# Will this change to a Trainium2 kernel pass its check?

The kernel runs 3 model parts in a row (ast, sdxl, stablelm) on the 8 cores of one Trainium2 chip. It is written with Tile and Bass and kept as a source tree under src/, which a build step joins into one file. The check builds it, runs it in the instruction-level simulator with the race detector on, and compares the outputs with a reference. The source before the change passes.

## The change

~~~diff
--- a/src/ast/layer.py
+++ b/src/ast/layer.py
@@ -4,7 +4,7 @@
 from src.common.attend import attend
 from src.common.consts import clear_qk, zero_row
 from src.common.dims import CORES, OWN
-def run(k, p, fillers, sdxl):
+def run(k, p, fillers, constants, sdxl):
     nc = k.nc
     clear_qk(k, p.Q, p.K, p.V)
     loaded = k.loaded("x", nc.vector)
@@ -15,7 +15,7 @@
         x = p.x_in if i == 0 else p.x
         qkv(k, p, i, x, [(x[:, a:z], tally, mark) for a, z, tally, mark in pieces], fillers.pop(0))
         p.ones = zero_row(k, p.Q)
-        attend(k, p, HEADS, window=26)
+        attend(k, p, HEADS, window=30, filler=constants if i == 0 else None)
         if i == 1:
             sdxl.load_wide(k, ("b_o",))
         pieces = out(k, p, i)
--- a/src/ast/plan.py
+++ b/src/ast/plan.py
@@ -7,7 +7,7 @@
 COLUMN_KEYS = ("g_a", "b_a", "b_q", "b_k", "g_m", "b_m", "b_up")
 WIDE_KEYS = ("b_v", "b_o", "b_down")
 def columns(k):
-    parts = [((key, i), k.ins[f"ast_{key}"][i, :]) for i in range(LAYERS) for key in COLUMN_KEYS]
+    parts = [(key, k.ins[f"ast_{key}"].rearrange("l n -> (l n)")) for key in COLUMN_KEYS]
     return Columns(k, "ast", KEPT + KEPT_PLAN["cols"][0], parts, SHARED + SHARED_PLAN["scratch"][0])
 def weights(k):
     out = []
--- a/src/common/arena.py
+++ b/src/common/arena.py
@@ -18,15 +18,15 @@
     recs=(27520, 64),
     onehot=(27584, 1024),
     nmc=(28608, 64),
-    nmcT=(28672, 576),
-    kvc=(29248, 832),
-    lm_tables=(30080, 512),
-    lm_cos=(30592, 672),
-    lm_sin=(31264, 672),
-    lm_masks=(31936, 512),
-    idle=(32448, 1024),
+    nmcT=(28672, 1152),
+    kvc=(29824, 832),
+    lm_tables=(30656, 512),
+    lm_cos=(31168, 672),
+    lm_sin=(31840, 672),
+    lm_masks=(32512, 512),
+    idle=(33024, 1024),
 )
-KEPT_BYTES = 33472
+KEPT_BYTES = 34048
 SHARED = KEPT + KEPT_BYTES
 SHARED_PLAN = dict(
     qT=(0, 1920),
@@ -45,7 +45,8 @@
     Vc=(35840, 3840),
     mem=(62208, 4096),
     memT=(51968, 4096),
-    PTc=(23296, 3840),
+    q2=(18688, 3840),
+    PTc=(22528, 3840),
     mix_tok=(27904, 2560),
     hT_all=(6400, 15360),
     sdxl_part=(21760, 15360),
--- a/src/common/attend.py
+++ b/src/common/attend.py
@@ -1,16 +1,18 @@
 from src.common.dims import ACTF, ALU, AXIS, BF16, HEAD, P, SCALE, UNIT
 from src.common.heads import mix_plan
 V_COLS = HEAD + 2
-def attend(k, p, heads, window):
+def attend(k, p, heads, window, filler=None):
     ex, nc = k.exchange, k.nc
     att = Attention(k, heads, p)
     k.stream.window(window, p.got["v"])
     def after_unit(u):
         k.dve.wait(nc.gpsimd, k.dve.at)
         ex.send("mix", mix_plan(heads, u, p.mixT, p.mix_in))
-    ready_qk = p.got["k"] + [p.got["q"], (k.pool, p.ones), (k.act, k.act.at)]
+    ready_qk = [p.got["k"], p.got["q"], (k.pool, p.ones), (k.act, k.act.at)]
     ex.sent("mix").wait(nc.vector, ex.sent("mix").at)
-    k.warm(14, k.arena.banks[7])
+    if filler:
+        filler()
+    k.warm(10, k.arena.banks[7])
     att.run(ready_qk, [p.got["v"]], after_unit)
     p.got["mix"] = ex.got("mix", 8 * heads.slots)
     nc.scalar.preload_act_table(ACTF.Gelu_apprx_tanh)
@@ -30,11 +32,12 @@
             tally.wait(nc.tensor, mark)
         last = len(self.h.units) - 1
         steps = [(u, tb, half) for u in range(last + 1) for tb in range(3) for half in range(2)]
-        def scores(n):
+        def scores(n, warm=0):
             for s in steps[:n]:
                 self.score(*s)
+                self.k.warm(warm, self.a_bank)
             del steps[:n]
-        scores(8)
+        scores(8, warm=1)
         self.row(0)
         lag = None
         for u in range(last + 1):
--- a/src/common/consts.py
+++ b/src/common/consts.py
@@ -12,9 +12,10 @@
 class Columns:
     def __init__(self, k, name, offset, parts, rows_at):
         self.k, self.name, self.parts, self.first = k, f"{name}_cols", parts, {}
-        total = 0
+        total, self.layer_cols = 0, {}
         for key, src in parts:
             self.first[key] = total
+            self.layer_cols[key] = src.shape[-1] // P // 2
             total += src.shape[-1] // P
         assert total <= P
         self.total = total
@@ -37,7 +38,8 @@
         for eng in (nc.vector, nc.scalar):
             k.dve.wait(eng, m)
     def get(self, key, start=0, n=1):
-        at = self.first[key] + start
+        key, layer = key if isinstance(key, tuple) else (key, 0)
+        at = self.first[key] + layer * self.layer_cols[key] + start
         return self.cols[:, at : at + n]
 def clear_qk(k, Q, K, V):
     nc = k.nc
--- a/src/common/core.py
+++ b/src/common/core.py
@@ -21,6 +21,8 @@
         self.idle_mark = self.dve.at
     def warm(self, n, bank):
         nc = self.nc
+        if not n:
+            return
         self.dve.wait(nc.tensor, self.idle_mark)
         bank.claim(nc.tensor)
         for _ in range(n):
--- a/src/common/qkv.py
+++ b/src/common/qkv.py
@@ -10,10 +10,6 @@
     for name, out, mine in (("k", p.kT, banks[0:2]), ("q", p.qT, banks[2:4])):
         channel_blocks(k, s, name, out, mine)
         plan = k_plan(s.heads, p.kT, p.K) if name == "k" else q_plan(s.heads, p.qT, p.Q)
-        if name == "k":
-            k.exchange.send(name, plan, ends=lambda d: f"k{d}")
-            p.got[name] = [k.exchange.got(f"k{d}", 1) for d in range(8)]
-            continue
         k.exchange.send(name, plan)
         p.got[name] = k.exchange.got(name, 8)
     for n, (entry, col, at, cols) in enumerate(s.pieces):
--- a/src/schedule.py
+++ b/src/schedule.py
@@ -25,7 +25,9 @@
     with section(k, "ast"):
         k.stream.add(stream_order(k, a, s, q))
         a.cols.load()
-        k.stream.window(31)
+        k.stream.window(2)
+        k.loaded("ast_cols", nc.sync)
+        k.stream.window(30)
         s.cols.load()
         q.cols.load()
         q.load_angles(k)
@@ -39,17 +41,18 @@
             memory.values(k, s)
         def warm():
             k.warm(8, k.arena.banks[5])
-        pieces = ast.run(k, a, [warm, warm, lambda: memory.turn(k, s), keys_values], s)
+        def constants():
+            s.cols.turn(k.arena.banks[5])
+            lm_plan.constants(k, q, *k.arena.banks[4:6])
+        pieces = ast.run(k, a, [warm, warm, lambda: memory.turn(k, s), keys_values], constants, s)
         ast.gather(k, a, y0_all)
         memory.send(k, s)
         s.load_wide(k, ("b_co", "b_down"))
     with section(k, "sdxl_attention", apart=(y0_all,)):
-        s.cols.turn(k.arena.banks[5])
         pieces = sdxl.attention(k, s, a.y0, pieces, a.x_mark)
         hand_over(k, y0_all, "y0", ranks=(0,))
     store(tc, outs[0], y0_all)
     with section(k, "sdxl"):
-        lm_plan.constants(k, q, *k.arena.banks[4:6])
         pieces = sdxl.rest(k, s, pieces)
     with section(k, "lm_heads", apart=(y1_all,)):
         lm.heads(k, q, pieces)
--- a/src/sdxl/cross_attention.py
+++ b/src/sdxl/cross_attention.py
@@ -1,93 +1,96 @@
 from src.common.dims import ACTF, ALU, AXIS, BF16, HEAD, OWN, P, SCALE
 from src.common.norm import layer_norm
-from src.common.qkv import Split, channel_blocks
+from src.common.proj import block_T
 from src.common.residual import project
-from src.sdxl.config import CHUNKS, EPS, HEADS, MEM, PIECES, WIDTH
-PARTS = ((0, 4), (4, 4), (8, 2))
-def sides(n):
-    return ((0, slice(0, HEAD), slice(0, n)), (1, slice(HEAD, P), slice(4, 4 + n)))
+from src.sdxl.config import CHUNKS, EPS, MEM, PIECES
+GROUPS = ((0, 4), (4, 4), (8, 2))
+V_COLS = HEAD + 1
 def queries(k, p, pieces):
-    cols = p.cols
+    nc, cols = k.nc, p.cols
     sources = [(p.x[:, a:z], tally, mark) for a, z, tally, mark in pieces]
     g, b = (lambda c: cols.get("g_c", c)), (lambda c: cols.get("b_c", c))
-    for tally, mark in layer_norm(k, p.x, sources, EPS, CHUNKS, g, b, k.arena.banks[6:8], on_act=3, filler=lambda: k.warm(8, k.arena.banks[5])):
-        tally.wait(k.nc.tensor, mark)
-    split = Split("sdxl", HEADS, CHUNKS, blocks=(("0", 5), ("1", 5)), pieces=PIECES)
-    k.exchange.sent("q").wait(k.nc.vector, k.exchange.sent("q").at)
-    channel_blocks(k, split, "cq", p.qT, k.arena.banks[0:2])
+    warm = lambda: k.warm(8, k.arena.banks[5])
+    for tally, mark in layer_norm(k, p.x, sources, EPS, CHUNKS, g, b, k.arena.banks[6:8], on_act=3, filler=warm):
+        tally.wait(nc.tensor, mark)
+    for half, bank in enumerate(k.arena.banks[0:2]):
+        w = k.stream.use(f"sdxl_cq{half}")
+        bank.claim(nc.tensor)
+        for j in range(5):
+            ins = block_T(k, bank.ap[:, j * OWN : (j + 1) * OWN], w, j * P, k.norm.hT, CHUNKS)
+        m = k.pe.tick(ins)
+        k.stream.release(f"sdxl_cq{half}", m)
+        k.pe.wait(nc.vector, m)
+        src = bank.ap[:, : 5 * OWN].rearrange("p (j n) -> p j n", j=5)
+        for side, rows in enumerate((slice(0, HEAD), slice(HEAD, P))):
+            k.dve.tick(nc.vector.tensor_copy(p.q2[rows, 5 * half : 5 * half + 5, side, :], src[rows]))
+        bank.give(k.dve)
     k.norm.hT_free = [(k.pe, k.pe.at)]
+    k.dve.wait(nc.tensor, k.dve.at)
 def scores(k, p, n):
     nc = k.nc
-    first, count = PARTS[n]
-    for side, rows, cols in sides(count):
-        bank = k.arena.banks[2 * (n % 2) + side]
-        bank.claim(nc.tensor)
-        for j in range(count):
-            out = bank.ap[:OWN, j * MEM : (j + 1) * MEM]
-            ins = nc.tensor.matmul(out, lhsT=p.qT[rows, first + j, :], rhs=p.KTc[rows, first + j, :], start=True, stop=True)
-        k.pe.wait(nc.vector, k.pe.tick(ins))
-        src = bank.ap[:OWN, : count * MEM].rearrange("t (j m) -> t j m", j=count)
-        k.dve.tick(nc.vector.tensor_reduce(p.nmc[:, n, cols], src, axis=AXIS.X, op=ALU.max, negate=True))
-        bank.give(k.dve)
+    bank = k.arena.banks[n % 2]
+    bank.claim(nc.tensor)
+    for j in range(4):
+        pair, side = 2 * n + j // 2, j % 2
+        ins = nc.tensor.matmul(bank.ap[:OWN, j * MEM : (j + 1) * MEM], lhsT=p.q2[:, pair, side, :], rhs=p.KTc[:, pair, :], start=True, stop=True)
+    k.pe.wait(nc.vector, k.pe.tick(ins))
+    src = bank.ap[:OWN].rearrange("t (j m) -> t j m", j=4)
+    k.dve.tick(nc.vector.tensor_reduce(p.nmc[:, 4 * n : 4 * n + 4], src, axis=AXIS.X, op=ALU.max, negate=True))
+    bank.give(k.dve)
     return k.dve.at
-def maxima(k, p, n, mark):
-    nc = k.nc
-    bank = k.arena.banks[7]
+def maxima(k, p, g, mark):
+    nc, bank = k.nc, k.arena.banks[7]
+    first, count = GROUPS[g]
     k.dve.wait(nc.tensor, mark)
     bank.claim(nc.tensor)
-    count = PARTS[n][1]
-    for _, rows, cols in sides(count):
-        out = bank.ap.bitcast(BF16)[rows.start : rows.start + count, :OWN]
-        ins = nc.tensor.transpose(out, p.nmc[:, n, cols], k.ident[:OWN, :OWN])
+    out = bank.ap.bitcast(BF16)[:count, : 2 * OWN]
+    for side in range(2):
+        src = p.nmc[:, 2 * first + side : 2 * (first + count) : 2]
+        ins = nc.tensor.transpose(out[:, side * OWN : (side + 1) * OWN], src, k.ident[:OWN, :OWN])
     k.pe.wait(nc.scalar, k.pe.tick(ins))
-    for _, rows, _ in sides(count):
-        part = slice(rows.start, rows.start + count)
-        k.act.tick(nc.scalar.copy(p.nmcT[part, n, :], bank.ap.bitcast(BF16)[part, :OWN]))
+    k.act.tick(nc.scalar.copy(p.nmcT[:count, g, :], out))
     bank.give(k.act)
     return k.act.at
-def probs(k, p, n, mark):
+def probs(k, p, g, mark):
     nc = k.nc
-    first, count = PARTS[n]
+    first, count = GROUPS[g]
     k.act.wait(nc.tensor, mark)
-    for side, rows, _ in sides(count):
-        bank = k.arena.banks[4 + side]
+    marks = []
+    for half in range(count // 2):
+        bank = k.arena.banks[2 + half]
         bank.claim(nc.tensor)
-        pick = slice(rows.start, rows.start + count)
-        for j in range(count):
-            out = bank.ap[:, j * OWN : (j + 1) * OWN]
-            nc.tensor.matmul(out, lhsT=p.KTc[rows, first + j, :], rhs=p.qT[rows, first + j, :], start=True, stop=False)
-            ins = nc.tensor.matmul(out, lhsT=p.onehot[pick, j, :], rhs=p.nmcT[pick, n, :], start=False, stop=True)
+        for j in range(2):
+            pair = first + 2 * half + j
+            out = bank.ap[:, j * 2 * OWN : (j + 1) * 2 * OWN]
+            nc.tensor.matmul(out, lhsT=p.KTc[:, pair, :], rhs=p.q2[:, pair].rearrange("p s n -> p (s n)"), start=True, stop=False)
+            ins = nc.tensor.matmul(out, lhsT=p.onehot[:, pair - first, :], rhs=p.nmcT[:, g, :], start=False, stop=True)
         k.pe.wait(nc.scalar, k.pe.tick(ins))
-        dst = p.PTc[:, 2 * first + side * count : 2 * first + (side + 1) * count, :]
-        src = bank.ap[:, : count * OWN].rearrange("r (j t) -> r j t", j=count)
-        k.act.tick(nc.scalar.activation(dst, src, ACTF.Exp, scale=SCALE))
+        dst = p.PTc[:, 2 * first + 4 * half : 2 * first + 4 * half + 4, :].rearrange("p h n -> p (h n)")
+        marks.append(k.act.tick(nc.scalar.activation(dst, bank.ap[:, : 4 * OWN], ACTF.Exp, scale=SCALE)))
         bank.give(k.act)
-    return k.act.at
-def values(k, p, n, mark):
+    return marks
+def values(k, p, g, marks):
     nc = k.nc
-    first, count = PARTS[n]
-    k.act.wait(nc.tensor, mark)
-    width = HEAD + 1
-    for side, _, _ in sides(count):
-        bank = k.arena.banks[2 * (n % 2) + side]
+    first, count = GROUPS[g]
+    for half in range(count // 2):
+        bank = k.arena.banks[4 + half]
+        k.act.wait(nc.tensor, marks[half])
         bank.claim(nc.tensor)
-        for j in range(count):
-            probs = p.PTc[:, 2 * first + side * count + j, :]
-            v = p.Vc[:, 2 * (first + j) + side, :width]
-            ins = nc.tensor.matmul(bank.ap[:OWN, j * width : (j + 1) * width], lhsT=probs, rhs=v, start=True, stop=True)
+        heads = slice(2 * first + 4 * half, 2 * first + 4 * half + 4)
+        for j in range(4):
+            h = heads.start + j
+            ins = nc.tensor.matmul(bank.ap[:OWN, j * V_COLS : (j + 1) * V_COLS], lhsT=p.PTc[:, h, :], rhs=p.Vc[:, h, :V_COLS], start=True, stop=True)
         k.pe.wait(nc.vector, k.pe.tick(ins))
-        src = bank.ap[:OWN, : count * width].rearrange("t (j e) -> t j e", j=count)
-        heads = slice(2 * first + side, 2 * (first + count), 2)
+        src = bank.ap[:OWN, : 4 * V_COLS].rearrange("t (j e) -> t j e", j=4)
         rec = p.rec[:, heads]
         k.dve.wait(nc.vector, k.dve.tick(nc.vector.reciprocal(rec, src[:, :, HEAD])))
-        wide = rec.unsqueeze(2).to_broadcast([OWN, count, HEAD])
+        wide = rec.unsqueeze(2).to_broadcast([OWN, 4, HEAD])
         k.dve.tick(nc.vector.tensor_tensor(p.mix_tok[:, heads, :], src[:, :, :HEAD], wide, op=ALU.mult))
         bank.give(k.dve)
     return k.dve.at
-def turn(k, p, n, mark):
-    nc = k.nc
-    first, count = PARTS[n]
-    bank = k.arena.banks[6]
+def turn(k, p, g, mark):
+    nc, bank = k.nc, k.arena.banks[6]
+    first, count = GROUPS[g]
     k.dve.wait(nc.tensor, mark)
     bank.claim(nc.tensor)
     out = bank.ap.bitcast(BF16)
@@ -100,27 +103,28 @@
     bank.give(k.act)
 def cross(k, p, pieces):
     nc = k.nc
+    k.pool.wait(nc.tensor, k.pool.at)
     queries(k, p, pieces)
-    k.loaded("sdxl_b_co", nc.vector)
-    xb_mark = k.dve.tick(nc.vector.tensor_tensor(p.xb[:], p.x[:], p.wide_of("b_co"), op=ALU.add))
-    k.dve.wait(nc.tensor, k.dve.at)
     tally, mark = p.got["memory"]
     tally.wait(nc.tensor, mark)
     k.exchange.sent("mix").wait(nc.vector, k.exchange.sent("mix").at)
     k.pe.wait(nc.scalar, k.pe.at)
-    marks = [scores(k, p, 0), scores(k, p, 1)]
-    rows = [maxima(k, p, 0, marks[0])]
+    marks = [scores(k, p, n) for n in range(4)]
+    rows = [maxima(k, p, 0, marks[1])]
+    marks.append(scores(k, p, 4))
     done = [probs(k, p, 0, rows[0])]
-    rows.append(maxima(k, p, 1, marks[1]))
-    marks.append(scores(k, p, 2))
+    rows.append(maxima(k, p, 1, marks[3]))
+    rows.append(maxima(k, p, 2, marks[4]))
     done.append(probs(k, p, 1, rows[1]))
-    rows.append(maxima(k, p, 2, marks[2]))
     m = values(k, p, 0, done[0])
     done.append(probs(k, p, 2, rows[2]))
     turn(k, p, 0, m)
     m = values(k, p, 1, done[1])
     turn(k, p, 1, m)
-    turn(k, p, 2, values(k, p, 2, done[2]))
+    m = values(k, p, 2, done[2])
+    k.loaded("sdxl_b_co", nc.vector)
+    xb_mark = k.dve.tick(nc.vector.tensor_tensor(p.xb[:], p.x[:], p.wide_of("b_co"), op=ALU.add))
+    turn(k, p, 2, m)
     k.act.wait(nc.tensor, k.act.at)
     return project(k, p, "sdxl_co", p.mix_in, CHUNKS, PIECES, k.arena.banks[0:4], xb_mark)
 
--- a/src/sdxl/layer.py
+++ b/src/sdxl/layer.py
@@ -1,6 +1,7 @@
 from src.common.attend import attend
 from src.common.consts import zero_row
 from src.common.dims import CORES, OWN
+from src.sdxl import memory
 from src.sdxl.config import HEADS
 from src.sdxl.cross_attention import cross
 from src.sdxl.mlp import mlp
@@ -10,6 +11,7 @@
     qkv(k, p, y0, pieces)
     p.ones = zero_row(k, p.Q)
     attend(k, p, HEADS, window=60)
+    memory.clear_q2(k, p)
     return out(k, p, y0)
 def rest(k, p, pieces):
     return mlp(k, p, cross(k, p, pieces))
--- a/src/sdxl/memory.py
+++ b/src/sdxl/memory.py
@@ -2,12 +2,18 @@
 from src.sdxl.config import CHUNKS, MEM, MEM_CHUNKS, OWN_KV
 def constants(k, p):
     nc = k.nc
-    k.pool.wait(nc.gpsimd, k.pool.at)
-    k.pool.tick(nc.gpsimd.memset(p.Vc[:, :, HEAD], 1.0))
-    for r in (0, HEAD):
-        src = k.ident[r : r + 4, r : r + 4].unsqueeze(2).to_broadcast([4, 4, P])
+    def pool(emit):
         k.pool.wait(nc.gpsimd, k.pool.at)
-        k.pool.tick(nc.gpsimd.tensor_copy(p.onehot[r : r + 4], src))
+        k.pool.tick(emit())
+    pool(lambda: nc.gpsimd.memset(p.Vc[:, :, HEAD], 1.0))
+    pool(lambda: nc.gpsimd.memset(p.nmcT[:], 0.0))
+    pool(lambda: nc.gpsimd.tensor_copy(p.onehot[:], k.ident[:, 0:4].unsqueeze(2).to_broadcast([P, 4, P])))
+def clear_q2(k, p):
+    nc = k.nc
+    k.pe.wait(nc.gpsimd, k.pe.at)
+    for side, rows in ((0, slice(HEAD, P)), (1, slice(0, HEAD))):
+        k.pool.wait(nc.gpsimd, k.pool.at)
+        k.pool.tick(nc.gpsimd.memset(p.q2[rows, :, side, :], 0.0))
 def turn(k, p):
     nc, banks, sums = k.nc, k.arena.banks, k.exchange.sent("sums")
     k.loaded("mem", nc.tensor)
--- a/src/sdxl/plan.py
+++ b/src/sdxl/plan.py
@@ -40,8 +40,9 @@
         self.KTc = a.shared("KTc", [P, CHUNKS, MEM], BF16)
         self.Vc = a.shared("Vc", [MEM, 2 * CHUNKS, HEAD + 2], BF16)
         self.onehot = a.kept("onehot", [P, 4, P], BF16)
-        self.nmc = a.kept("nmc", [OWN, 3, 8], BF16)
-        self.nmcT = a.kept("nmcT", [P, 3, OWN], BF16)
+        self.q2 = a.shared("q2", [P, CHUNKS, 2, OWN], BF16)
+        self.nmc = a.kept("nmc", [OWN, 2 * CHUNKS], BF16)
+        self.nmcT = a.kept("nmcT", [P, 3, 2 * OWN], BF16)
         self.PTc = a.shared("PTc", [P, 2 * CHUNKS, OWN], BF16)
         self.mix_tok = a.shared("mix_tok", [OWN, 2 * CHUNKS, HEAD], BF16)
         self.rec = a.kept("stats", [OWN, 2 * CHUNKS], F32, tag="sdxl_rec")
~~~

## Review

The change enlarges nmcT, adds a shared tile q2 at offset 18688, and moves PTc to 22528. Which tiles does the unchanged arena table place around those offsets?

~~~text
$ cat -n src/common/arena.py | sed -n '1,80p'
1	from src.common.dims import BANK, BF16, F32, P
2	from src.common.tally import Slot
3	RING = 91 * 1024
4	KEPT = RING
5	KEPT_PLAN = dict(
6	    ident=(0, 256),
7	    cols=(256, 1024),
8	    wide=(1280, 9216),
9	    x=(10496, 5120),
10	    xb=(15616, 5120),
11	    xn=(20736, 2560),
12	    hT=(23296, 1920),
13	    mix_in=(25216, 1920),
14	    stats=(27136, 192),
15	    small=(27328, 64),
16	    nm2=(27392, 64),
17	    nmb=(27456, 64),
18	    recs=(27520, 64),
19	    onehot=(27584, 1024),
20	    nmc=(28608, 64),
21	    nmcT=(28672, 576),
22	    kvc=(29248, 832),
23	    lm_tables=(30080, 512),
24	    lm_cos=(30592, 672),
25	    lm_sin=(31264, 672),
26	    lm_masks=(31936, 512),
27	    idle=(32448, 1024),
28	)
29	KEPT_BYTES = 33472
30	SHARED = KEPT + KEPT_BYTES
31	SHARED_PLAN = dict(
32	    qT=(0, 1920),
33	    kT=(1920, 1920),
34	    v=(3840, 2560),
35	    Q=(6400, 3840),
36	    K=(10240, 4608),
37	    V=(14848, 3840),
38	    PT0=(18688, 4608),
39	    PT1=(23296, 4608),
40	    mixT=(27904, 2304),
41	    mixn0=(30208, 384),
42	    mixn1=(30592, 384),
43	    scratch=(30976, 2304),
44	    KTc=(33280, 2560),
45	    Vc=(35840, 3840),
46	    mem=(62208, 4096),
47	    memT=(51968, 4096),
48	    PTc=(23296, 3840),
49	    mix_tok=(27904, 2560),
50	    hT_all=(6400, 15360),
51	    sdxl_part=(21760, 15360),
52	    ast_hT=(39680, 2304),
53	    ast_hid=(41984, 4608),
54	    ast_part=(46592, 1536),
55	    ast_sums=(48128, 1536),
56	    sums_in=(39680, 17920),
57	    hid=(57600, 7680),
58	    act0=(65280, 768),
59	    act1=(66048, 768),
60	    lm_hT=(0, 10752),
61	    lm_xres=(10752, 1536),
62	    lm_mix_all=(12288, 10240),
63	    lm_q=(22528, 1344),
64	    lm_k=(23872, 1344),
65	    lm_t0=(25216, 1344),
66	    lm_t1=(26560, 1344),
67	    lm_spun0=(27904, 1344),
68	    lm_spun1=(29248, 1344),
69	    lm_Q=(30592, 2688),
70	    lm_K=(33280, 2688),
71	    lm_PT0=(35968, 1920),
72	    lm_PT1=(37888, 1920),
73	    lm_V=(39808, 1600),
74	    lm_mix=(41408, 1536),
75	    lm_mixT=(42944, 1280),
76	    lm_vT=(44224, 1344),
77	    lm_x_odd=(45568, 2560),
78	    lm_y=(48128, 1536),
79	    lm_rows=(49664, 12288),
80	)
~~~

The table puts PT0 at 18688 to 23296, PT1 at 23296, hT_all from 6400, sdxl_part from 21760, mix_tok at 27904, V at 14848 to 18688. In what order does the unchanged schedule load, turn and use the columns, constants and stream windows?

~~~text
$ cat -n src/schedule.py | sed -n '1,80p'
1	from concourse import mybir
2	from src.ast import layer as ast
3	from src.ast import plan as ast_plan
4	from src.common.chip import rank_of
5	from src.common.consts import identity
6	from src.common.core import Core
7	from src.common.dims import TOKENS
8	from src.common.norm import NormBuffers
9	from src.common.section import hand_over, section
10	from src.sdxl import layer as sdxl
11	from src.sdxl import memory
12	from src.sdxl import plan as sdxl_plan
13	from src.stablelm import layer as lm
14	from src.stablelm import plan as lm_plan
15	from src.stablelm.config import BLOCKS
16	def run(tc, ins, outs):
17	    nc = tc.nc
18	    k = Core(tc, ins, outs)
19	    k.norm = NormBuffers(k)
20	    y0_all = k.dram_tensor("y0_all", [TOKENS, 768])
21	    y1_all = k.dram_tensor("y1_all", [TOKENS, 1280])
22	    a = ast_plan.Plan(k)
23	    s = sdxl_plan.Plan(k, a)
24	    q = lm_plan.Plan(k, s)
25	    with section(k, "ast"):
26	        k.stream.add(stream_order(k, a, s, q))
27	        a.cols.load()
28	        k.stream.window(31)
29	        s.cols.load()
30	        q.cols.load()
31	        q.load_angles(k)
32	        q.load_table(k)
33	        k.start_warm()
34	        identity(k)
35	        k.norm.start(k)
36	        memory.constants(k, s)
37	        def keys_values():
38	            memory.keys(k, s)
39	            memory.values(k, s)
40	        def warm():
41	            k.warm(8, k.arena.banks[5])
42	        pieces = ast.run(k, a, [warm, warm, lambda: memory.turn(k, s), keys_values], s)
43	        ast.gather(k, a, y0_all)
44	        memory.send(k, s)
45	        s.load_wide(k, ("b_co", "b_down"))
46	    with section(k, "sdxl_attention", apart=(y0_all,)):
47	        s.cols.turn(k.arena.banks[5])
48	        pieces = sdxl.attention(k, s, a.y0, pieces, a.x_mark)
49	        hand_over(k, y0_all, "y0", ranks=(0,))
50	    store(tc, outs[0], y0_all)
51	    with section(k, "sdxl"):
52	        lm_plan.constants(k, q, *k.arena.banks[4:6])
53	        pieces = sdxl.rest(k, s, pieces)
54	    with section(k, "lm_heads", apart=(y1_all,)):
55	        lm.heads(k, q, pieces)
56	        sdxl.gather(k, s, y1_all)
57	        hand_over(k, y1_all, "y1", ranks=(0,))
58	    store(tc, outs[1], y1_all)
59	    with section(k, "lm_attention", apart=q.rows):
60	        lm.rest(k, q)
61	        for t in range(3):
62	            hand_over(k, q.rows[t], f"lm_y{t}", ranks=(0,))
63	        k.exchange.drain()
64	    for (first, n), rows in zip(BLOCKS, q.rows):
65	        store(tc, outs[2][first : first + n, :], rows)
66	    print("loads outside the windows:", k.stream.late)
67	def stream_order(k, a, s, q):
68	    items, early = a.items(k), s.early_items(k)
69	    def before(name, new):
70	        at = [e.name for e in items].index(name)
71	        items[at:at] = new
72	    before("ast1_k", early[:1])
73	    before("ast1_up0", early[1:])
74	    return items + sdxl_plan.weights(k) + lm_plan.weights(k)
75	def store(tc, out, src):
76	    for arm in tc.SwitchCoreId([mybir.EngineType.SP]):
77	        if rank_of(arm) == 0:
78	            tc.nc.sync.dma_start(out=out[:, :], in_=src[: out.shape[0], :])
~~~

The core lines in the change show that warm waits for the idle mark and claims a bank. In Attention, which bank is a_bank?

~~~text
$ cat -n src/common/attend.py | sed -n '1,80p'
1	from src.common.dims import ACTF, ALU, AXIS, BF16, HEAD, P, SCALE, UNIT
2	from src.common.heads import mix_plan
3	V_COLS = HEAD + 2
4	def attend(k, p, heads, window):
5	    ex, nc = k.exchange, k.nc
6	    att = Attention(k, heads, p)
7	    k.stream.window(window, p.got["v"])
8	    def after_unit(u):
9	        k.dve.wait(nc.gpsimd, k.dve.at)
10	        ex.send("mix", mix_plan(heads, u, p.mixT, p.mix_in))
11	    ready_qk = p.got["k"] + [p.got["q"], (k.pool, p.ones), (k.act, k.act.at)]
12	    ex.sent("mix").wait(nc.vector, ex.sent("mix").at)
13	    k.warm(14, k.arena.banks[7])
14	    att.run(ready_qk, [p.got["v"]], after_unit)
15	    p.got["mix"] = ex.got("mix", 8 * heads.slots)
16	    nc.scalar.preload_act_table(ACTF.Gelu_apprx_tanh)
17	    k.warm(8, k.arena.banks[5])
18	class Attention:
19	    def __init__(self, k, heads, p):
20	        self.k, self.h = k, heads
21	        self.Q, self.K, self.V, self.mixT, self.PT, self.mixn = p.Q, p.K, p.V, p.mixT, p.PT, p.mixn
22	        b = k.arena.banks
23	        self.s_banks, self.t_banks, self.a_bank, self.r_bank = b[0:2], [b[2:4], b[4:6]], b[6], b[7]
24	        self.nm2, self.nmb, self.recs = p.maxima
25	        self.row_marks, self.t_marks, self.norm_marks = {}, {}, {}
26	    def run(self, ready_qk, ready_v, after_unit):
27	        nc = self.k.nc
28	        self.ready_v, self.after_unit = ready_v, after_unit
29	        for tally, mark in ready_qk:
30	            tally.wait(nc.tensor, mark)
31	        last = len(self.h.units) - 1
32	        steps = [(u, tb, half) for u in range(last + 1) for tb in range(3) for half in range(2)]
33	        def scores(n):
34	            for s in steps[:n]:
35	                self.score(*s)
36	            del steps[:n]
37	        scores(8)
38	        self.row(0)
39	        lag = None
40	        for u in range(last + 1):
41	            for j in range(3):
42	                self.probs(u, j)
43	                if lag is not None:
44	                    self.values(*lag)
45	                lag = (u, j)
46	                if j == 1 and u > 0:
47	                    self.turn(u - 1)
48	                if j == 1 and u < last:
49	                    self.row(u + 1)
50	                scores(4 if (u, j) == (0, 0) else 2)
51	        self.values(*lag)
52	        self.turn(last)
53	    def score(self, u, tb, half):
54	        k, nc = self.k, self.k.nc
55	        slot, q0, _ = self.h.units[u]
56	        bank = self.s_banks[half]
57	        bank.claim(nc.tensor)
58	        q = self.Q[:, q0 + tb * P : q0 + (tb + 1) * P]
59	        m = k.pe.tick(nc.tensor.matmul(bank.ap[:, :UNIT], lhsT=q, rhs=self.K[:, slot, half * UNIT : (half + 1) * UNIT], start=True, stop=True))
60	        k.pe.wait(nc.vector, m)
61	        k.dve.tick(nc.vector.tensor_reduce(self.nm2[:, u % 2, tb, half : half + 1], bank.ap[:, :UNIT], axis=AXIS.X, op=ALU.max, negate=True))
62	        bank.give(k.dve)
63	        if (tb, half) == (2, 1):
64	            k.dve.wait(nc.vector, k.dve.at)
65	            if u >= 2:
66	                k.pe.wait(nc.vector, self.row_marks[u - 2][0])
67	            nm = self.nm2[:, u % 2]
68	            k.dve.tick(nc.vector.tensor_tensor(self.nmb[:, u % 2, 0:3], nm[:, :, 0], nm[:, :, 1], op=ALU.min))
69	            self.row_marks[u] = [None, k.dve.at]
70	    def row(self, u):
71	        k, nc = self.k, self.k.nc
72	        _, q0, _ = self.h.units[u]
73	        k.dve.wait(nc.tensor, self.row_marks[u][1])
74	        self.r_bank.claim(nc.tensor)
75	        out = self.r_bank.ap[HEAD : HEAD + 1]
76	        for tb in range(3):
77	            ins = nc.tensor.matmul(out[:, tb * P : (tb + 1) * P], lhsT=self.nmb[:, u % 2, tb : tb + 1], rhs=k.ident[:], start=True, stop=True)
78	        m = self.row_marks[u][0] = k.pe.tick(ins)
79	        k.pe.wait(nc.scalar, m)
80	        self.row_marks[u][1] = k.act.tick(nc.scalar.copy(self.Q[HEAD : HEAD + 1, q0 : q0 + UNIT], out[:, :UNIT]))
~~~

The same attention class also holds the later functions. Which banks, marks and waits do the probability and mix steps use at lines 80 to 148?

~~~text
$ cat -n src/common/attend.py | sed -n '80,148p'
80	        self.row_marks[u][1] = k.act.tick(nc.scalar.copy(self.Q[HEAD : HEAD + 1, q0 : q0 + UNIT], out[:, :UNIT]))
81	        self.r_bank.give(k.act)
82	    def probs(self, u, j):
83	        k, nc = self.k, self.k.nc
84	        slot, q0, _ = self.h.units[u]
85	        if j == 0:
86	            k.act.wait(nc.tensor, self.row_marks[u][1])
87	        pair = self.t_banks[(3 * u + j) % 2]
88	        for i, bank in enumerate(pair):
89	            bank.claim(nc.tensor)
90	            keys = self.K[:, slot, (2 * j + i) * P : (2 * j + i + 1) * P]
91	            ins = nc.tensor.matmul(bank.ap[:, :UNIT], lhsT=keys, rhs=self.Q[:, q0 : q0 + UNIT], start=True, stop=True)
92	        k.pe.wait(nc.scalar, k.pe.tick(ins))
93	        first = 2 + 2 * ((3 * u + j) % 2)
94	        src = k.arena.psum[:, first : first + 2, :UNIT]
95	        pt = self.PT[u % 2]
96	        if j == 0:
97	            pt.claim(nc.scalar)
98	        self.t_marks[u, j] = k.act.tick(nc.scalar.activation(pt.ap[:, 2 * j : 2 * j + 2, :], src, ACTF.Exp, scale=SCALE))
99	        for bank in pair:
100	            bank.give(k.act)
101	    def values(self, u, j):
102	        k, nc = self.k, self.k.nc
103	        slot, _, _ = self.h.units[u]
104	        if (u, j) == (0, 0):
105	            for tally, mark in self.ready_v:
106	                tally.wait(nc.tensor, mark)
107	        if j == 0:
108	            self.a_bank.claim(nc.tensor)
109	        k.act.wait(nc.tensor, self.t_marks[u, j])
110	        pt, n = self.PT[u % 2], HEAD + 1
111	        for c in (2 * j, 2 * j + 1):
112	            v = self.V[:, c, V_COLS * slot : V_COLS * slot + n]
113	            for tb in range(3):
114	                ins = nc.tensor.matmul(
115	                    self.a_bank.ap[:, tb * n : (tb + 1) * n],
116	                    lhsT=pt.ap[:, c, tb * P : (tb + 1) * P],
117	                    rhs=v,
118	                    start=(c, tb) == (0, 0),
119	                    stop=c == 5,
120	                    skip_group_check=True,
121	                )
122	        if j < 2:
123	            return
124	        k.pe.wait(nc.vector, k.pe.tick(ins))
125	        pt.give(k.pe)
126	        sums = self.a_bank.ap[:, : 3 * n].rearrange("t (b n) -> t b n", b=3)
127	        rec = self.recs[:, u % 2, 0:3]
128	        k.dve.wait(nc.vector, k.dve.tick(nc.vector.reciprocal(rec, sums[:, :, HEAD])))
129	        mixn = self.mixn[u % 2]
130	        mixn.claim(nc.vector)
131	        k.dve.tick(nc.vector.tensor_tensor(mixn.ap, sums[:, :, :HEAD], rec.unsqueeze(2).to_broadcast([P, 3, HEAD]), op=ALU.mult))
132	        self.a_bank.give(k.dve)
133	        self.norm_marks[u] = k.dve.at
134	    def turn(self, u):
135	        k, nc = self.k, self.k.nc
136	        slot, q0, _ = self.h.units[u]
137	        rows = self.h.mix_rows(slot)
138	        k.dve.wait(nc.tensor, self.norm_marks[u])
139	        self.r_bank.claim(nc.tensor)
140	        out, mixn = self.r_bank.ap.bitcast(BF16)[rows], self.mixn[u % 2]
141	        for tb in range(3):
142	            ins = nc.tensor.transpose(out[:, tb * P : (tb + 1) * P], mixn.ap[:, tb, :], k.ident[:])
143	        k.pe.wait(nc.vector, k.pe.tick(ins))
144	        mixn.give(k.pe)
145	        at = self.h.mix_col(slot) + (q0 - 2 * slot * UNIT)
146	        k.dve.tick(nc.vector.tensor_copy(self.mixT[rows, at : at + UNIT], out[:, :UNIT]))
147	        self.r_bank.give(k.dve)
148	        self.after_unit(u)
~~~

The change sends k with a single tally instead of eight ends, and calls k.exchange.got for it. How does Exchange count receipts, sent marks and drains?

~~~text
$ cat -n src/common/exchange.py | sed -n '1,60p'
1	from concourse import bass
2	from src.common.chip import ARMS, ENGINES, FAR, NEAR, place_of, rank_of
3	from src.common.dims import CORES
4	from src.common.tally import Tally
5	PORTS = 32
6	class Exchange:
7	    def __init__(self, k):
8	        self.k, self.nc = k, k.nc
9	        self.arrivals, self.departures = {}, {}
10	    def arrived(self, name):
11	        if name not in self.arrivals:
12	            self.arrivals[name] = Tally(self.k.tc, f"arrived_{name}")
13	        return self.arrivals[name]
14	    def sent(self, name):
15	        if name not in self.departures:
16	            self.departures[name] = Tally(self.k.tc, f"sent_{name}")
17	        return self.departures[name]
18	    def send(self, name, plan, distances=range(CORES), ends=None):
19	        ends = ends or (lambda d: name)
20	        for d in distances:
21	            self.arrived(ends(d))
22	        counts, idle = set(), []
23	        for arm in self.nc.gpsimd.switch_core_id(n=ARMS):
24	            me = rank_of(arm)
25	            transfers = []
26	            for mask, group in ((NEAR, range(0, 4)), (FAR, range(4, 8))):
27	                pieces = []
28	                for d in group:
29	                    if d not in distances:
30	                        continue
31	                    moves = plan(me, me ^ d)
32	                    end = dict(write_sem=self.arrived(ends(d)).sem, **place_of(arm, me ^ d))
33	                    moves = [m for src, dst in moves for m in cut(src, dst)]
34	                    if mask == FAR:
35	                        moves = moves[len(moves) // 2 :] + moves[: len(moves) // 2]
36	                    pieces += [([src], [bass.Dst(dst, **end)]) for src, dst in moves]
37	                if pieces:
38	                    transfers.append(bass.RemoteDMATransfer(dma_engine_mask=mask, pieces=pieces))
39	            if transfers:
40	                self.nc.gpsimd.remote_dma_fused(transfers, local_sem=self.sent(name).sem)
41	                counts.add(ENGINES * len(transfers))
42	            else:
43	                idle.append(rank_of(arm))
44	        assert len(counts) == 1, (name, counts)
45	        if idle:
46	            for arm in self.nc.gpsimd.switch_core_id(n=ARMS):
47	                if rank_of(arm) in idle:
48	                    self.nc.gpsimd.sem_inc(self.sent(name).sem, max(counts))
49	        self.sent(name).expect(counts.pop())
50	    def got(self, name, senders):
51	        return self.arrived(name), self.arrived(name).expect(ENGINES * senders)
52	    def drain(self, *names):
53	        for name, tally in self.departures.items():
54	            if not names or name in names:
55	                tally.wait(self.nc.gpsimd, tally.at)
56	def cut(src, dst):
57	    side = dst if "SB" in str(dst.space) else src
58	    first, n = side.start_partition(), side.shape[0]
59	    edges = [0] + [e for e in range(1, n) if (first + e) % PORTS == 0] + [n]
60	    return [(src[a:z], dst[a:z]) for a, z in zip(edges, edges[1:])]
~~~

The change adds q2 to the SDXL plan. Which shared tiles does the plan create?

~~~text
$ cat -n src/sdxl/plan.py | sed -n '1,66p'
1	from src.common.arena import KEPT, KEPT_PLAN, SHARED, SHARED_PLAN
2	from src.common.consts import Columns
3	from src.common.dims import BF16, CORES, F32, HEAD, OWN, P, TOKENS, UNIT
4	from src.common.stream import Entry, Side, rows
5	from src.common.tally import Slot
6	from src.sdxl.config import CHUNKS, MEM, MEM_CHUNKS, OWN_BLOCKS, OWN_HIDDEN, OWN_KV, WIDTH
7	COLUMN_KEYS = ("g_a", "b_a", "g_c", "b_c", "g_m", "b_m", "b_gate", "b_up")
8	WIDE_KEYS = ("b_o", "b_co", "b_down")
9	def halves(k, key):
10	    w = k.ins[f"sdxl_w_{key}"]
11	    return [Entry(f"sdxl_{key}{i}", rows(w, 0, CHUNKS, 640 * i, 640), CHUNKS, 640) for i in range(2)]
12	def memory_weights(k):
13	    return [Entry(f"sdxl_{key}", rows(k.ins[f"sdxl_w_{key}"], 0, MEM_CHUNKS), MEM_CHUNKS, OWN_KV) for key in ("ck", "cv")]
14	def weights(k):
15	    out = []
16	    for key in ("k", "q", "v", "o", "cq", "co"):
17	        out += halves(k, key)
18	    for key in ("gate", "up"):
19	        out.append(Entry(f"sdxl_{key}", rows(k.ins[f"sdxl_w_{key}"], 0, CHUNKS), CHUNKS, OWN_HIDDEN))
20	    out.append(Entry("sdxl_down", rows(k.ins["sdxl_w_down"], 0, OWN_BLOCKS), OWN_BLOCKS, WIDTH))
21	    return out
22	class Plan:
23	    def __init__(self, k, ast):
24	        a = k.arena
25	        self.got = ast.got
26	        self.cols = self.columns(k)
27	        self.x = a.kept("x", [OWN, WIDTH], F32, tag="sdxl_x")
28	        self.xb = a.kept("xb", [OWN, WIDTH], F32, tag="sdxl_xb")
29	        self.y1 = a.kept("x", [OWN, WIDTH], BF16, tag="sdxl_y1")
30	        self.wide = a.kept("wide", [OWN, len(WIDE_KEYS), WIDTH], BF16, tag="sdxl_wide")
31	        self.qT, self.kT = (a.shared(n, [P, CHUNKS, OWN], BF16, tag=f"sdxl_{n}") for n in ("qT", "kT"))
32	        self.v = a.shared("v", [OWN, WIDTH], BF16, tag="sdxl_v")
33	        self.Q, self.K, self.V, self.PT, self.mixn, self.mix_in = ast.Q, ast.K, ast.V, ast.PT, ast.mixn, ast.mix_in
34	        self.maxima = ast.maxima
35	        self.mixT = a.shared("mixT", [P, 3 * UNIT], BF16, tag="sdxl_mixT")
36	        self.mem = a.shared("mem", [MEM, MEM_CHUNKS * P], BF16)
37	        self.memT = a.shared("memT", [P, MEM_CHUNKS, MEM], BF16)
38	        self.k_own = a.kept("kvc", [P, 2, MEM], BF16, tag="k_own")
39	        self.v_own = a.put("v_own", [MEM, OWN_KV], BF16, KEPT + KEPT_PLAN["kvc"][0] + 512)
40	        self.KTc = a.shared("KTc", [P, CHUNKS, MEM], BF16)
41	        self.Vc = a.shared("Vc", [MEM, 2 * CHUNKS, HEAD + 2], BF16)
42	        self.onehot = a.kept("onehot", [P, 4, P], BF16)
43	        self.nmc = a.kept("nmc", [OWN, 3, 8], BF16)
44	        self.nmcT = a.kept("nmcT", [P, 3, OWN], BF16)
45	        self.PTc = a.shared("PTc", [P, 2 * CHUNKS, OWN], BF16)
46	        self.mix_tok = a.shared("mix_tok", [OWN, 2 * CHUNKS, HEAD], BF16)
47	        self.rec = a.kept("stats", [OWN, 2 * CHUNKS], F32, tag="sdxl_rec")
48	        self.hT_all = a.shared("hT_all", [P, CORES, CHUNKS, OWN], BF16)
49	        self.acts = [Slot(a.shared(f"act{i}", [P, UNIT], BF16)[:]) for i in range(2)]
50	        self.hid = a.shared("hid", [P, OWN_BLOCKS, TOKENS], BF16)
51	        self.part = a.shared("sdxl_part", [P, 6, WIDTH], BF16)
52	        self.sums_in = a.put("sums_in", [OWN, CORES, WIDTH], BF16, SHARED + SHARED_PLAN["sums_in"][0] - 2 * WIDTH)
53	    def wide_of(self, key):
54	        return self.wide[:, WIDE_KEYS.index(key), :]
55	    def columns(self, k):
56	        parts = [(key, k.ins[f"sdxl_{key}"][:]) for key in COLUMN_KEYS]
57	        return Columns(k, "sdxl", KEPT + KEPT_PLAN["cols"][0] + 480, parts, SHARED + SHARED_PLAN["scratch"][0] + 256)
58	    def early_items(self, k):
59	        return [
60	            Side("mem", lambda: k.side("mem", self.mem[:], k.ins["sdxl_mem"][:, :]), 4096),
61	            *memory_weights(k),
62	        ]
63	    def load_wide(self, k, keys):
64	        k.dve.wait(k.nc.sync, k.dve.at)
65	        for key in keys:
66	            k.side(f"sdxl_{key}", self.wide_of(key), k.ins[f"sdxl_{key}"][:].partition_broadcast(OWN))
~~~

Open hazards: q2 at 18688 to 22528 overlaps PT0, hT_all and sdxl_part; PTc moves into PT0; the summed k count; the new warm on bank 6. Who writes hT_all in the SDXL MLP and what orders that?

~~~text
$ cat -n src/sdxl/mlp.py | sed -n '1,79p'
1	from src.common.dims import ALU, CORES, OWN, P
2	from src.common.heads import token_runs
3	from src.common.mlp import Mlp, biased, hidden, share
4	from src.sdxl.config import CHUNKS, EPS, OWN_BLOCKS, PIECES
5	ORDER = (3, 4, 5, 0, 1, 2)
6	def mlp(k, p, pieces):
7	    cols = p.cols
8	    c = Mlp(
9	        "sdxl",
10	        CHUNKS,
11	        OWN_BLOCKS,
12	        gated=True,
13	        pieces=PIECES,
14	        eps=EPS,
15	        gain=lambda c: cols.get("g_m", c),
16	        shift=lambda c: cols.get("b_m", c),
17	        bias=lambda name, m: cols.get(f"b_{name}", m),
18	        wide=("sdxl_b_down", p.wide_of("b_down")),
19	        groups=(((0, 1), "pair"), ((2, 3), "die"), ((4, 5, 6, 7), "far")),
20	        entry=lambda name, m: (f"sdxl_{name}", m, m == OWN_BLOCKS - 1),
21	        window=60,
22	        on_act=3,
23	        lands_on=("q", "k", "v", "mix", "memory"),
24	    )
25	    share(k, p, c, pieces)
26	    xb_mark = biased(k, p, c)
27	    hidden(k, p, c)
28	    partial(k, p)
29	    return collect(k, p, xb_mark)
30	def partial(k, p):
31	    nc, banks = k.nc, k.arena.banks
32	    w = k.stream.use("sdxl_down")
33	    n = 0
34	    for tb in ORDER:
35	        for _, _, at, cols in PIECES:
36	            bank = banks[n % 6]
37	            bank.claim(nc.tensor)
38	            for m in range(OWN_BLOCKS):
39	                lhsT = p.hid[:, m, tb * P : (tb + 1) * P]
40	                ins = nc.tensor.matmul(bank.ap[:, :cols], lhsT=lhsT, rhs=w[:, m, at : at + cols], start=m == 0, stop=m == OWN_BLOCKS - 1)
41	            eng, tally = ((nc.vector, k.dve), (nc.scalar, k.act))[n % 2]
42	            k.pe.wait(eng, k.pe.tick(ins))
43	            dst, src = p.part[:, tb, at : at + cols], bank.ap[:, :cols]
44	            tally.tick(nc.vector.tensor_copy(dst, src) if tally is k.dve else nc.scalar.copy(dst, src))
45	            bank.give(tally)
46	            n += 1
47	        for slot in range(1, CORES):
48	            if (OWN * slot + OWN - 1) // P == tb:
49	                for tally in (k.dve, k.act):
50	                    tally.wait(nc.gpsimd, tally.at)
51	                send_slot(k, p, slot)
52	    k.stream.release("sdxl_down")
53	def send_slot(k, p, slot):
54	    runs = token_runs(0, at=OWN * slot)
55	    moves = [(p.part[q : q + n, chunk, :], p.sums_in[row : row + n, slot, :]) for row, n, chunk, q in runs]
56	    k.exchange.send("sums", lambda me, to: moves, distances=(slot,), ends=lambda d: "sums_far" if d > 3 else "sums_near")
57	def collect(k, p, xb_mark):
58	    nc, ex, out = k.nc, k.exchange, []
59	    far, near = ex.got("sums_far", 4), ex.got("sums_near", 3)
60	    for tally in (k.dve, k.act):
61	        tally.wait(nc.tensor, tally.at)
62	    banks = k.arena.banks[0:4]
63	    for first, slots, got in ((True, (4, 5, 6, 7), far), (False, (1, 2, 3), near)):
64	        got[0].wait(nc.tensor, got[1])
65	        for (_, _, at, cols), bank in zip(PIECES, banks):
66	            part = slice(at, at + cols)
67	            if first:
68	                bank.claim(nc.tensor)
69	                nc.tensor.matmul(bank.ap[:OWN, :cols], lhsT=k.ident[:OWN, :OWN], rhs=p.part[:OWN, 0, part], start=True, stop=False)
70	            for s in slots:
71	                ins = nc.tensor.matmul(bank.ap[:OWN, :cols], lhsT=k.ident[:OWN, :OWN], rhs=p.sums_in[:, s, part], start=False, stop=s == 3)
72	            if not first:
73	                k.pe.wait(nc.vector, k.pe.tick(ins))
74	                k.dve.wait(nc.vector, xb_mark)
75	                m = k.dve.tick(nc.vector.tensor_tensor(p.y1[:, part], bank.ap[:OWN, :cols], p.xb[:, part], op=ALU.add))
76	                bank.give(k.dve)
77	                out.append((at, at + cols, k.dve, m))
78	    p.x_mark = k.dve.at
79	    return out
~~~

The shared table gives hT_all 6400 to 21760, so its top 3072 bytes lie under q2. How does the common MLP code address hT_all when it sends, and does a handshake precede the send?

~~~text
$ cat -n src/common/mlp.py | sed -n '1,80p'
1	from src.common.dims import ACTF, ALU, OWN, P
2	from src.common.norm import layer_norm
3	class Mlp:
4	    def __init__(self, layer, chunks, blocks, gated, pieces, eps, gain, shift, bias, wide, groups, entry, window, on_act, lands_on=()):
5	        self.on_act, self.lands_on = on_act, lands_on
6	        self.layer, self.chunks, self.blocks, self.gated, self.pieces = layer, chunks, blocks, gated, pieces
7	        self.eps, self.gain, self.shift, self.bias, self.wide = eps, gain, shift, bias, wide
8	        self.groups, self.entry, self.window = groups, entry, window
9	        self.width = chunks * P
10	def share(k, p, c, pieces, filler=None):
11	    nc, ex = k.nc, k.exchange
12	    sources = [(p.x[:, a:z], tally, mark) for a, z, tally, mark in pieces]
13	    out = p.hT_all[:, 0]
14	    sent = ex.sent(c.groups[-1][1])
15	    for eng in (nc.vector, nc.scalar):
16	        sent.wait(eng, sent.at)
17	    p.h_ready = layer_norm(k, p.x, sources, c.eps, c.chunks, c.gain, c.shift, k.arena.banks[6:8], c.on_act, out=out, filler=filler)
18	    for tally, mark in p.h_ready:
19	        tally.wait(nc.gpsimd, mark)
20	    if c.lands_on:
21	        ex.drain(*c.lands_on)
22	    src = out.rearrange("p c n -> p (c n)")
23	    names = {s: name for slots, name in c.groups for s in slots if s}
24	    to_slot = lambda me, to: [(src, p.hT_all[:, me ^ to].rearrange("p c n -> p (c n)"))]
25	    ex.send(c.groups[-1][1], to_slot, distances=list(names), ends=lambda d: names[d])
26	    for slots, name in c.groups:
27	        p.got[name] = ex.got(name, sum(1 for s in slots if s))
28	def biased(k, p, c):
29	    k.loaded(c.wide[0], k.nc.vector)
30	    return k.dve.tick(k.nc.vector.tensor_tensor(p.xb[:, : c.width], p.x[:, : c.width], c.wide[1], op=ALU.add))
31	def hidden(k, p, c):
32	    nc, banks = k.nc, k.arena.banks
33	    unit = 0
34	    k.warm(5, banks[5])
35	    names = ("gate", "up") if c.gated else ("up",)
36	    for tally, mark in p.h_ready:
37	        tally.wait(nc.tensor, mark)
38	    for slots, got in c.groups:
39	        tally, mark = p.got[got]
40	        tally.wait(nc.tensor, mark)
41	        if slots is c.groups[-1][0]:
42	            k.stream.window(c.window, (tally, mark))
43	        n = len(slots)
44	        cols = slice(slots[0] * OWN, (slots[-1] + 1) * OWN)
45	        for m in range(c.blocks):
46	            out = p.hid[:, m, cols]
47	            for i, name in enumerate(names):
48	                bank = banks[(len(names) * unit + i) % 6]
49	                entry, block, last = c.entry(name, m)
50	                w = k.stream.use(entry)
51	                bank.claim(nc.tensor)
52	                for j in range(c.chunks):
53	                    ins = nc.tensor.matmul(
54	                        bank.ap[:, : n * OWN].rearrange("p (r n) -> p r n", r=n),
55	                        lhsT=w[:, j, block * P : (block + 1) * P],
56	                        rhs=p.hT_all[:, slots[0] : slots[-1] + 1, j, :],
57	                        start=j == 0,
58	                        stop=j == c.chunks - 1,
59	                    )
60	                mark = k.pe.tick(ins)
61	                if last and slots is c.groups[-1][0]:
62	                    k.stream.release(entry, mark)
63	                bias, src = c.bias(name, m), bank.ap[:, : n * OWN]
64	                if i == 0:
65	                    act = p.acts[unit % 2] if c.gated else None
66	                    k.pe.wait(nc.scalar, mark)
67	                    if c.gated:
68	                        act.claim(nc.scalar)
69	                    a = k.act.tick(nc.scalar.activation(act.ap[:, : n * OWN] if c.gated else out, src, ACTF.Gelu_apprx_tanh, bias=bias))
70	                    bank.give(k.act)
71	                else:
72	                    k.pe.wait(nc.vector, mark)
73	                    k.act.wait(nc.vector, a)
74	                    k.dve.tick(nc.vector.scalar_tensor_tensor(out, src, bias, act.ap[:, : n * OWN], ALU.add, ALU.mult))
75	                    bank.give(k.dve)
76	                    act.give(k.dve)
77	            unit += 1
78	    nc.scalar.preload_act_table(ACTF.Exp)
79	    for tally in (k.act, k.dve):
80	        tally.wait(nc.tensor, tally.at)
~~~

The change calls cross after the section boundary and clears q2 before it. Does a section boundary hold all cores or all engines together, and what does hand_over wait for?

~~~text
$ cat -n src/common/section.py | sed -n '1,25p'
1	from contextlib import contextmanager
2	from src.common.dims import CORES
3	from src.common.chip import ARMS, rank_of
4	from src.common.tally import Tally
5	@contextmanager
6	def section(k, name, apart=()):
7	    fin = Tally(k.tc, f"done_{name}")
8	    done = {(fin.sem, 1): [t[:] for t in k.arena.placed if t not in apart] + [k.arena.psum[:]] + [t[:] for t in k.dram if t not in apart]}
9	    k.section_done = done
10	    with k.tc.tile_critical(name=name, done=done):
11	        pool = k.nc.gpsimd
12	        for t in k.arena.placed + k.dram:
13	            pool.clobber_nop([pool.lower_ap(t[:])])
14	        yield
15	        for tally in (k.pe, k.act, k.dve, k.pool):
16	            tally.wait(pool, tally.at)
17	        pool.sem_inc(fin.sem, 1)
18	def hand_over(k, tensor, name, ranks=range(CORES)):
19	    nc, arrived = k.nc, k.exchange.arrived(name)
20	    fin = Tally(k.tc, f"handed_{name}")
21	    for arm in nc.gpsimd.switch_core_id(n=ARMS):
22	        if rank_of(arm) in ranks:
23	            nc.gpsimd.wait_ge(arrived.sem, arrived.at)
24	    nc.gpsimd.sem_inc(fin.sem, 1)
25	    k.section_done[fin.sem, 1] = [tensor[:]]
~~~

The exchange lines show named arrival and departure counters. Which lines in src send, receive or drain exchanges, so that the waits a fast core meets between its attention and its MLP are listed?

~~~text
$ grep -rnE 'exchange\.|ex\.(send|got|sent)|got\[' src
src/sdxl/self_attention.py:34:    tally, mark = p.got["mix"]
src/sdxl/self_attention.py:37:    ex.sent("y0").wait(nc.vector, ex.sent("y0").at)
src/sdxl/layer.py:18:    k.exchange.send("y1", lambda me, to: [(p.y1[:, :], y1_all[me * OWN : (me + 1) * OWN, :])] if to == 0 else [])
src/sdxl/layer.py:19:    k.exchange.got("y1", CORES)
src/sdxl/mlp.py:56:    k.exchange.send("sums", lambda me, to: moves, distances=(slot,), ends=lambda d: "sums_far" if d > 3 else "sums_near")
src/sdxl/mlp.py:59:    far, near = ex.got("sums_far", 4), ex.got("sums_near", 3)
src/sdxl/mlp.py:64:        got[0].wait(nc.tensor, got[1])
src/sdxl/memory.py:12:    nc, banks, sums = k.nc, k.arena.banks, k.exchange.sent("sums")
src/sdxl/memory.py:57:    k.exchange.send("memory", lambda me, to: key_moves(p, me) + value_moves(p, me))
src/sdxl/memory.py:58:    p.got["memory"] = k.exchange.got("memory", 8)
src/sdxl/cross_attention.py:16:    k.exchange.sent("q").wait(k.nc.vector, k.exchange.sent("q").at)
src/sdxl/cross_attention.py:107:    tally, mark = p.got["memory"]
src/sdxl/cross_attention.py:109:    k.exchange.sent("mix").wait(nc.vector, k.exchange.sent("mix").at)
src/schedule.py:63:        k.exchange.drain()
src/common/section.py:19:    nc, arrived = k.nc, k.exchange.arrived(name)
src/common/mlp.py:14:    sent = ex.sent(c.groups[-1][1])
src/common/mlp.py:25:    ex.send(c.groups[-1][1], to_slot, distances=list(names), ends=lambda d: names[d])
src/common/mlp.py:27:        p.got[name] = ex.got(name, sum(1 for s in slots if s))
src/common/mlp.py:39:        tally, mark = p.got[got]
src/common/attend.py:7:    k.stream.window(window, p.got["v"])
src/common/attend.py:10:        ex.send("mix", mix_plan(heads, u, p.mixT, p.mix_in))
src/common/attend.py:11:    ready_qk = p.got["k"] + [p.got["q"], (k.pool, p.ones), (k.act, k.act.at)]
src/common/attend.py:12:    ex.sent("mix").wait(nc.vector, ex.sent("mix").at)
src/common/attend.py:14:    att.run(ready_qk, [p.got["v"]], after_unit)
src/common/attend.py:15:    p.got["mix"] = ex.got("mix", 8 * heads.slots)
src/common/qkv.py:14:            k.exchange.send(name, plan, ends=lambda d: f"k{d}")
src/common/qkv.py:15:            p.got[name] = [k.exchange.got(f"k{d}", 1) for d in range(8)]
src/common/qkv.py:17:        k.exchange.send(name, plan)
src/common/qkv.py:18:        p.got[name] = k.exchange.got(name, 8)
src/common/qkv.py:30:            k.exchange.sent("v").wait(eng, k.exchange.sent("v").at)
src/common/qkv.py:42:    k.exchange.send("v", v_plan(s.heads, p.v, p.V))
src/common/qkv.py:43:    p.got["v"] = k.exchange.got("v", 8)
src/common/qkv.py:59:            k.exchange.sent(name).wait(eng, k.exchange.sent(name).at)
src/ast/layer.py:26:    k.exchange.send("y0", lambda me, to: [(p.y0[:, :], y0_all[me * OWN : (me + 1) * OWN, :])] if to == 0 else [])
src/ast/layer.py:27:    k.exchange.got("y0", CORES)
src/ast/mlp.py:35:    ex.sent("sum").wait(nc.vector, ex.sent("sum").at)
src/ast/mlp.py:42:    ex.send("sum", lambda me, to: [(p.part[:], p.sums_in[:])], distances=(1,))
src/ast/mlp.py:43:    p.got["sum"] = ex.got("sum", 1)
src/ast/mlp.py:53:    tally, mark = p.got["sum"]
src/ast/attention.py:26:    tally, mark = p.got["mix"]
(51 lines in all)
~~~

The exchange grep lists self_attention and its waits on mix and y0. What does the unchanged SDXL self attention do after attend, and does any wait there hold a core until another has finished cross attention?

~~~text
$ cat -n src/sdxl/self_attention.py | sed -n '1,38p'
1	from src.common.dims import ALU
2	from src.common.norm import layer_norm
3	from src.common.qkv import Split, kqv
4	from src.common.residual import project
5	from src.sdxl.config import CHUNKS, EPS, HEADS, PIECES, WIDTH
6	WRAP = 768
7	def qkv(k, p, y0, pieces):
8	    cols = p.cols
9	    marks = [(y0[:, a:z], tally, mark) for a, z, tally, mark in pieces]
10	    marks.append((y0[:, : WIDTH - WRAP], *marks[-1][1:]))
11	    ready = layer_norm(
12	        k,
13	        y0,
14	        marks,
15	        EPS,
16	        WRAP // 128,
17	        lambda c: cols.get("g_a", c),
18	        lambda c: cols.get("b_a", c),
19	        k.arena.banks[6:8],
20	        on_act=2,
21	        filler=lambda: k.warm(8, k.arena.banks[5]),
22	        targets=lambda b: [b, b + 6] if b < 4 else [b],
23	    )
24	    for tally, mark in ready:
25	        tally.wait(k.nc.tensor, mark)
26	    kqv(k, p, Split("sdxl", HEADS, CHUNKS, blocks=(("0", 5), ("1", 5)), pieces=PIECES, on_act=("q",)), k.arena.banks)
27	def out(k, p, y0):
28	    nc, ex = k.nc, k.exchange
29	    bias = p.wide_of("b_o")
30	    k.loaded("sdxl_b_o", nc.vector)
31	    k.dve.wait(nc.vector, p.x_mark)
32	    k.dve.tick(nc.vector.tensor_tensor(p.xb[:, :WRAP], y0[:, :], bias[:, :WRAP], op=ALU.add))
33	    m = k.dve.tick(nc.vector.tensor_tensor(p.xb[:, WRAP:], y0[:, : WIDTH - WRAP], bias[:, WRAP:], op=ALU.add))
34	    tally, mark = p.got["mix"]
35	    k.stream.window(80, (tally, mark))
36	    tally.wait(nc.tensor, mark)
37	    ex.sent("y0").wait(nc.vector, ex.sent("y0").at)
38	    return project(k, p, "sdxl_o", p.mix_in, CHUNKS, PIECES, k.arena.banks[0:4], m)
~~~

The MLP sends its normed slice into slot me^to of hT_all after waiting for its own norm and the drain of its own sends, and no handshake was seen; cross attention precedes that in one section. Of the exchange counters, self_attention's own lines wait on mix and y0. Does src hold any barrier, raw wait or further send between SDXL cross attention and the MLP send?

~~~text
$ grep -rnE 'barrier|all_core|\.send\(|wait_ge|sem_inc|remote_dma' src
src/sdxl/layer.py:18:    k.exchange.send("y1", lambda me, to: [(p.y1[:, :], y1_all[me * OWN : (me + 1) * OWN, :])] if to == 0 else [])
src/sdxl/mlp.py:56:    k.exchange.send("sums", lambda me, to: moves, distances=(slot,), ends=lambda d: "sums_far" if d > 3 else "sums_near")
src/sdxl/memory.py:57:    k.exchange.send("memory", lambda me, to: key_moves(p, me) + value_moves(p, me))
src/schedule.py:44:        memory.send(k, s)
src/common/section.py:17:        pool.sem_inc(fin.sem, 1)
src/common/section.py:23:            nc.gpsimd.wait_ge(arrived.sem, arrived.at)
src/common/section.py:24:    nc.gpsimd.sem_inc(fin.sem, 1)
src/common/mlp.py:25:    ex.send(c.groups[-1][1], to_slot, distances=list(names), ends=lambda d: names[d])
src/common/tally.py:15:            eng.wait_ge(self.sem, mark)
src/common/exchange.py:40:                self.nc.gpsimd.remote_dma_fused(transfers, local_sem=self.sent(name).sem)
src/common/exchange.py:48:                    self.nc.gpsimd.sem_inc(self.sent(name).sem, max(counts))
src/common/attend.py:10:        ex.send("mix", mix_plan(heads, u, p.mixT, p.mix_in))
src/common/qkv.py:14:            k.exchange.send(name, plan, ends=lambda d: f"k{d}")
src/common/qkv.py:17:        k.exchange.send(name, plan)
src/common/qkv.py:42:    k.exchange.send("v", v_plan(s.heads, p.v, p.V))
src/ast/layer.py:26:    k.exchange.send("y0", lambda me, to: [(p.y0[:, :], y0_all[me * OWN : (me + 1) * OWN, :])] if to == 0 else [])
src/ast/mlp.py:42:    ex.send("sum", lambda me, to: [(p.part[:], p.sums_in[:])], distances=(1,))
src/stablelm/output.py:7:    ex.send("lm_mix", lambda me, to: [(src, p.mix_all[:, me].rearrange("p b n -> p (b n)"))])
src/stablelm/output.py:26:        ex.send(f"lm_y{t}", lambda me, to: [(p.y[:n, t, :], dst(me))] if to == 0 else [])
src/stablelm/inputs.py:30:    ex.send("lm_h", lambda me, to: [(src, p.hT_all[:, me].rearrange("p c n -> p (c n)"))] if me < SENDERS else [])
src/stablelm/inputs.py:47:    ex.send("lm_x", plan)
~~~

That list shows no barrier anywhere in src and no further send between SDXL cross attention and the send at src/common/mlp.py line 25.

## Verdict

1. The change adds q2 at shared bytes 18688 to 22528, written and read in cross attention. hT_all holds 6400 to 21760 (src/common/arena.py line 50), eight slots of 15360/8 = 1920 bytes: slot 6 at 17920 to 19840, slot 7 at 19840 to 21760. Both overlap q2.
2. src/common/mlp.py lines 24 and 25 write a peer's slot me^to. Before sending, the sender waits for its own norm and drains its own sends (lines 18 to 21). The grep over src shows no barrier. Its last input from the peer is mix or memory, both sent before the peer's cross attention.
3. Before, cross attention used qT, KTc, Vc, PTc at 23296 and mix_tok at 27904, all outside hT_all. Now a faster core can write q2 while its owner clears, fills or reads it: a data race, the heaviest risk.
4. Closed: the local reuse of PT0 (clear_q2 waits for the PE count, and PE reads PT0); nmcT zeros (cross waits for the pool count on PE); bank 6 warm (PE order, claim).
5. The summed k count matches q, since a later k needs every peer's mix; likely safe.

Forecast: data race.

## The check

~~~text
tile_stack_ast_sdxl_stablelm.py: 37 modules, 1995 lines
E   concourse.bass_interp.WorkerRaceCondition: Worker process crashed during simulation: 2 (exit code 1), 3 (exit code 1), 4 (exit code 1), 5 (exit code 1), 7 (exit code 1), 8 (exit code 1)
E   Worker 2 raised bass_rust.RaceCondition: Multi-core race on timed_kernel/hT_all_150: prior op issued by core 1, current op issued by core 7 (detected on core 1)
E   WRITE(timed_kernel/hT_all_150) without proper synchronization with prior op READ(timed_kernel/q2_144) which is core 1 PE instruction #1448, but this WRITE is only synchronized with core 1 PE instructions through #1281.
E   Prior Instruction I-9904 :  PE Matmult wait:S[arrived_memory]>=64 out=[dt.float32@psum_set:[[4096, 96], [1, 128]]] in=[dt.bfloat16@timed_kernel/KTc_141_set:[[1280, 128], [1, 128]], dt.bfloat16@timed_kernel/q2_144_set:[[1920, 128], [1, 96]]] start_tensor_calc=True stop_tensor_calc=True tile_size=(128, 128) tile_position=(0, 0)  layer=timed_kernel
E   Current Instruction I-10154 :  PL RemoteDMAHostgenTriggerAnt out=[dt.bfloat16@timed_kernel/hT_all_150_set+960:[[7680, 32], [1, 960]], dt.bfloat16@timed_kernel/hT_all_150_set+246720:[[7680, 32], [1, 960]], dt.bfloat16@timed_kernel/hT_all_150_set+492480:[[7680, 32], [1, 960]], dt.bfloat16@timed_kernel/hT_all_150_set+738240:[[7680, 32], [1, 960]], dt.bfloat16@timed_kernel/hT_all_150_set+1920:[[7680, 32], [1, 960]], dt.bfloat16@timed_kernel/hT_all_150_set+247680:[[7680, 32], [1, 960]], dt.bfloat16@timed_kernel/hT_all_150_set+493440:[[7680, 32], [1, 960]], dt.bfloat16@timed_kernel/hT_all_150_set+739200:[[7680, 32], [1, 960]], dt.bfloat16@timed_kernel/hT_all_150_set+2880:[[7680, 32], [1, 960]], dt.bfloat16@timed_kernel/hT_all_150_set+248640:[[7680, 32], [1, 960]], dt.bfloat16@timed_kernel/hT_all_150_set+494400:[[7680, 32], [1, 960]], dt.bfloat16@timed_kernel/hT_all_150_set+740160:[[7680, 32], [1, 960]], dt.bfloat16@timed_kernel/hT_all_150_set+495360:[[7680, 32], [1, 960]], dt.bfloat16@timed_kernel/hT_all_150_set+741120:[[7680, 32], [1, 960]], dt.bfloat16@timed_kernel/hT_all_150_set+384
E   Prior READ AP: PhysicalAccessPattern(ap=[[1920, 128], [1, 96]], offset=0, dtype=dt.bfloat16, dynamic_ap_info=None, memref='timed_kernel/q2_144', memsetref='timed_kernel/q2_144_set', shape_register=None, bass_ap=None)
E   Current WRITE AP: PhysicalAccessPattern(ap=[[7680, 32], [1, 960]], offset=251520, dtype=dt.bfloat16, dynamic_ap_info=None, memref='timed_kernel/hT_all_150', memsetref='timed_kernel/hT_all_150_set', shape_register=None, bass_ap=None)
E   Shadow view of prior READ:1850
E   Shadow view of current WRITE:2075
E   Prior Instruction Traceback:
E     File "test_sim_stack_ast_sdxl_stablelm.py", line 1161, in test_tile_stack_ast_sdxl_stablelm
E       _rtest()
E     File "test_sim_stack_ast_sdxl_stablelm.py", line 867, in test_tile_stack_ast_sdxl_stablelm
E       _ret = tile_stack_ast_sdxl_stablelm_kernel(tc, ins, outs)
E     File "src/main.py:25, in tile_stack_ast_sdxl_stablelm_kernel
E       schedule__run(tc, ins, outs)
E     File "src/schedule.py:56, in schedule__run
E       pieces = sdxl_layer__rest(k, s, pieces)
E     File "src/sdxl/layer.py:17, in sdxl_layer__rest
E       return sdxl_mlp__mlp(k, p, sdxl_cross_attention__cross(k, p, pieces))
E     File "src/sdxl/cross_attention.py:112, in sdxl_cross_attention__cross
E       marks = [sdxl_cross_attention__scores(k, p, n) for n in range(4)]
E     File "src/sdxl/cross_attention.py:35, in sdxl_cross_attention__scores
E       ins = nc.tensor.matmul(bank.ap[:common_dims__OWN, j * sdxl_config__MEM : (j + 1) * sdxl_config__MEM], lhsT=p.q2[:, pair, side, :], rhs=p.KTc[:, pair, :], start=True, stop=True)
E   Current Instruction Traceback:
E     File "test_sim_stack_ast_sdxl_stablelm.py", line 1161, in test_tile_stack_ast_sdxl_stablelm
E       _rtest()
E     File "test_sim_stack_ast_sdxl_stablelm.py", line 867, in test_tile_stack_ast_sdxl_stablelm
E       _ret = tile_stack_ast_sdxl_stablelm_kernel(tc, ins, outs)
E     File "src/main.py:25, in tile_stack_ast_sdxl_stablelm_kernel
E       schedule__run(tc, ins, outs)
E     File "src/schedule.py:56, in schedule__run
E       pieces = sdxl_layer__rest(k, s, pieces)
E     File "src/sdxl/layer.py:17, in sdxl_layer__rest
E       return sdxl_mlp__mlp(k, p, sdxl_cross_attention__cross(k, p, pieces))
E     File "src/sdxl/mlp.py:25, in sdxl_mlp__mlp
E       common_mlp__share(k, p, c, pieces)
E     File "src/common/mlp.py:25, in common_mlp__share
E       ex.send(c.groups[-1][1], to_slot, distances=list(names), ends=lambda d: names[d])
E     File "src/common/exchange.py:40, in send
E       self.nc.gpsimd.remote_dma_fused(transfers, local_sem=self.sent(name).sem)
E     File "concourse/bass.py", line 778, in checked
E   (The other workers' errors are in this exception's `raised`, and on stderr.)
1 failed
~~~

## Finding the cause

The race is core 7's send into hT_all against core 1's PE read of q2, so q2 needs bytes free of peers' early writes. Offset 41984 holds ast_hid, 4608 bytes. Which engines write and read hid and the neighbouring tiles in the AST MLP?

~~~text
$ cat -n src/ast/mlp.py | sed -n '1,65p'
1	from src.ast.config import CHUNKS, EPS, OWN_BLOCKS, PIECES
2	from src.common.dims import ALU, OWN
3	from src.common.mlp import Mlp, biased, hidden, share
4	def mlp(k, p, i, pieces, last, filler):
5	    cols = p.cols
6	    c = Mlp(
7	        f"ast{i}",
8	        CHUNKS,
9	        OWN_BLOCKS,
10	        gated=False,
11	        pieces=PIECES,
12	        eps=EPS,
13	        gain=lambda c: cols.get(("g_m", i), c),
14	        shift=lambda c: cols.get(("b_m", i), c),
15	        bias=lambda name, m: cols.get(("b_up", i), m),
16	        wide=(f"b_down{i}", p.wide_of("b_down", i)),
17	        groups=(((0, 1), "pair"),),
18	        entry=lambda name, m: (f"ast{i}_up{m // CHUNKS}", m % CHUNKS, m % CHUNKS == CHUNKS - 1),
19	        window=30,
20	        on_act=2,
21	    )
22	    share(k, p, c, pieces, filler)
23	    xb_mark = biased(k, p, c)
24	    hidden(k, p, c)
25	    sibling(k, p, i)
26	    return own(k, p, i, xb_mark, p.y0 if last else p.x)
27	def product(k, p, i, group, bank, at, cols, stop):
28	    for m in range(OWN_BLOCKS):
29	        w = k.stream.use(f"ast{i}_down{m // CHUNKS}")
30	        lhsT = p.hid[:, m, group * OWN : (group + 1) * OWN]
31	        ins = k.nc.tensor.matmul(bank.ap[:OWN, :cols], lhsT=lhsT, rhs=w[:, m % CHUNKS, at : at + cols], start=m == 0, stop=stop and m == OWN_BLOCKS - 1)
32	    return ins
33	def sibling(k, p, i):
34	    nc, ex = k.nc, k.exchange
35	    ex.sent("sum").wait(nc.vector, ex.sent("sum").at)
36	    for (_, _, at, cols), bank in zip(PIECES, k.arena.banks[0:2]):
37	        bank.claim(nc.tensor)
38	        k.pe.wait(nc.vector, k.pe.tick(product(k, p, i, 1, bank, at, cols, True)))
39	        k.dve.tick(nc.vector.tensor_copy(p.part[:, at : at + cols], bank.ap[:OWN, :cols]))
40	        bank.give(k.dve)
41	    k.dve.wait(nc.gpsimd, k.dve.at)
42	    ex.send("sum", lambda me, to: [(p.part[:], p.sums_in[:])], distances=(1,))
43	    p.got["sum"] = ex.got("sum", 1)
44	def own(k, p, i, xb_mark, x):
45	    nc, out = k.nc, []
46	    banks = k.arena.banks[2:4]
47	    for (_, _, at, cols), bank in zip(PIECES, banks):
48	        bank.claim(nc.tensor)
49	        ins = product(k, p, i, 0, bank, at, cols, False)
50	    m = k.pe.tick(ins)
51	    for j in range(2):
52	        k.stream.release(f"ast{i}_down{j}", m)
53	    tally, mark = p.got["sum"]
54	    tally.wait(nc.tensor, mark)
55	    k.stream.window(25, (tally, mark))
56	    for (_, _, at, cols), bank in zip(PIECES, banks):
57	        part = slice(at, at + cols)
58	        ins = nc.tensor.matmul(bank.ap[:OWN, :cols], lhsT=k.ident[:OWN, :OWN], rhs=p.sums_in[:, part], start=False, stop=True)
59	        k.pe.wait(nc.vector, k.pe.tick(ins))
60	        k.dve.wait(nc.vector, xb_mark)
61	        m = k.dve.tick(nc.vector.tensor_tensor(x[:, part], bank.ap[:OWN, :cols], p.xb[:, part], op=ALU.add))
62	        bank.give(k.dve)
63	        out.append((at, at + cols, k.dve, m))
64	    p.x_mark = k.dve.at
65	    return out
~~~

The bytes from 41984 also lie under sums_in and later LM tiles. How does the projection after cross attention chain PE and DVE?

~~~text
$ cat -n src/common/residual.py | sed -n '1,20p'
1	from src.common.dims import ALU, OWN
2	from src.common.proj import tokens_major
3	def project(k, p, layer, lhs, chunks, pieces, banks, xb_mark, first=0):
4	    nc, out = k.nc, []
5	    for n, ((entry, col, at, cols), bank) in enumerate(zip(pieces, banks)):
6	        w = k.stream.use(f"{layer}{entry}")
7	        bank.claim(nc.tensor)
8	        m = k.pe.tick(tokens_major(k, bank.ap[:OWN, :cols], lhs, w, chunks, col, cols))
9	        if n + 1 == len(pieces) or pieces[n + 1][0] != entry:
10	            k.stream.release(f"{layer}{entry}", m)
11	        k.pe.wait(nc.vector, m)
12	        out.append(add(k, p.x, p.xb, bank, at, cols, xb_mark))
13	    p.x_mark = k.dve.at
14	    return out
15	def add(k, x, xb, bank, at, cols, xb_mark):
16	    k.dve.wait(k.nc.vector, xb_mark)
17	    part = slice(at, at + cols)
18	    m = k.dve.tick(k.nc.vector.tensor_tensor(x[:, part], bank.ap[:OWN, :cols], xb[:, part], op=ALU.add))
19	    bank.give(k.dve)
20	    return (at, at + cols, k.dve, m)
~~~

The mlp.share lines let the pool send after h_ready. Which engine ticks make h_ready in layer_norm, and what do they wait for from the residual pieces?

~~~text
$ cat -n src/common/norm.py | sed -n '1,68p'
1	from src.common.dims import ACTF, ALU, BF16, F32, OWN, P
2	class NormBuffers:
3	    def __init__(self, k):
4	        a = k.arena
5	        self.stats = a.kept("stats", [OWN, 8, 6], F32)
6	        self.small = a.kept("small", [OWN, 8], F32)
7	        self.xn = a.kept("xn", [OWN, 1280], BF16)
8	        self.hT = a.kept("hT", [P, 10, OWN], BF16)
9	        self.xn_free = []
10	        self.hT_free = []
11	    def start(self, k):
12	        k.pool.tick(k.nc.gpsimd.memset(self.small[:, 7:8], -0.5))
13	def statistics(k, pieces, eps, again=0):
14	    nc, b = k.nc, k.norm
15	    V = nc.vector
16	    for i, (src, tally, mark) in enumerate(pieces):
17	        tally.wait(V, mark)
18	        k.dve.tick(V.bn_stats(b.stats[:, i, :], src))
19	    k.dve.wait(V, k.dve.at)
20	    n = len(pieces)
21	    if again:
22	        k.dve.wait(V, k.dve.tick(V.tensor_copy(b.stats[:, n : n + again, :], b.stats[:, :again, :])))
23	    mean, var, rs = b.small[:, 0:1], b.small[:, 1:2], b.small[:, 2:3]
24	    m = k.dve.tick(V.bn_aggr(b.small[:, 0:2], b.stats[:, : n + again, :].rearrange("p a b -> p (a b)")))
25	    k.dve.wait(V, m)
26	    k.dve.wait(nc.gpsimd, k.dve.tick(V.tensor_scalar(rs, var, eps, None, ALU.add)))
27	    k.pool.wait(nc.gpsimd, k.pool.at)
28	    k.pool.wait(V, k.pool.tick(nc.gpsimd.tensor_tensor(rs, rs, b.small[:, 7:8], op=ALU.pow)))
29	    return mean, rs
30	def layer_norm(k, x, pieces, eps, blocks, gain, shift, banks, on_act, targets=None, out=None, cols=None, again=0, filler=None):
31	    nc, b = k.nc, k.norm
32	    out = b.hT if out is None else out
33	    cols = cols or slice(0, OWN)
34	    targets = targets or (lambda block: [block])
35	    mean, rs = statistics(k, pieces, eps, again)
36	    for tally, mark in b.xn_free:
37	        tally.wait(nc.vector, mark)
38	    half = (blocks + 1) // 2
39	    marks = []
40	    for a, z in ((0, half), (half, blocks)):
41	        part = slice(a * P, z * P)
42	        marks.append(k.dve.tick(nc.vector.tensor_scalar(b.xn[:, part], x[:, part], mean, rs, ALU.subtract, ALU.mult)))
43	    if filler:
44	        filler()
45	    split = blocks - on_act
46	    groups = [(0, split, banks[0], nc.vector, k.dve), (split, blocks, banks[1], nc.scalar, k.act)]
47	    turned = []
48	    for a, z, bank, _, _ in groups:
49	        bank.claim(nc.tensor)
50	        for c in range(a, z):
51	            k.dve.wait(nc.tensor, marks[0 if c < half else 1])
52	            dst = bank.ap.bitcast(BF16)[:, (c - a) * OWN : (c - a + 1) * OWN]
53	            t = nc.tensor.transpose(dst, b.xn[:, c * P : (c + 1) * P], k.ident[:OWN, :OWN])
54	        turned.append(k.pe.tick(t))
55	    b.xn_free = [(k.pe, k.pe.at)]
56	    for (a, z, bank, eng, tally), mark in zip(groups, turned):
57	        k.pe.wait(eng, mark)
58	        for t2, m2 in b.hT_free:
59	            t2.wait(eng, m2)
60	        for c in range(a, z):
61	            src = bank.ap.bitcast(BF16)[:, (c - a) * OWN : (c - a + 1) * OWN][:, cols]
62	            for to in targets(c):
63	                if eng is nc.vector:
64	                    k.dve.tick(nc.vector.tensor_scalar(out[:, to, :], src, gain(to), shift(to), ALU.mult, ALU.add))
65	                else:
66	                    k.act.tick(nc.scalar.activation(out[:, to, :], src, ACTF.Identity, bias=shift(to), scale=gain(to)))
67	        bank.give(tally)
68	    return [(k.dve, k.dve.at), (k.act, k.act.at)]
~~~

The LM inputs also send to peers, into tiles at 0 and up. What do those LM sends wait for?

~~~text
$ cat -n src/stablelm/inputs.py | sed -n '1,48p'
1	from src.common.dims import P
2	from src.common.heads import token_runs
3	from src.common.norm import layer_norm
4	from src.stablelm.config import EPS, OWN, OWN_COLS, SENDERS, Y_WIDTH, positions
5	STATS = ((0, 320), (320, 640), (640, 768), (768, 960), (960, 1280))
6	def share(k, p, pieces):
7	    nc, ex, cols = k.nc, k.exchange, p.cols
8	    sources = []
9	    for a, z in STATS:
10	        tally, mark = [(t, m) for first, end, t, m in pieces if first < z][-1]
11	        sources.append((p.y1[:, a:z], tally, mark))
12	    ready = layer_norm(
13	        k,
14	        p.y1,
15	        sources,
16	        EPS,
17	        Y_WIDTH // P,
18	        lambda c: cols.get("g_a", c),
19	        lambda c: cols.get("b_a", c),
20	        k.arena.banks[6:8],
21	        on_act=3,
22	        targets=lambda b: [b, b + 10] if b < 6 else [b],
23	        out=p.hT,
24	        cols=slice(1, 96, 2),
25	        again=3,
26	    )
27	    for tally, mark in ready:
28	        tally.wait(nc.gpsimd, mark)
29	    src = p.hT[:].rearrange("p c n -> p (c n)")
30	    ex.send("lm_h", lambda me, to: [(src, p.hT_all[:, me].rearrange("p c n -> p (c n)"))] if me < SENDERS else [])
31	    p.got["lm_h"] = ex.got("lm_h", SENDERS)
32	    k.stream.window(40, p.got["lm_h"])
33	def residual(k, p):
34	    nc, ex = k.nc, k.exchange
35	    pick = k.ident[: 2 * OWN, 1 : 2 * OWN : 2]
36	    for bank, at, n in zip(k.arena.banks[0:3], (0, 512, 1024), (512, 512, 256)):
37	        bank.claim(nc.tensor)
38	        ins = nc.tensor.matmul(bank.ap[:OWN, :n], lhsT=pick, rhs=p.y1[:, at : at + n], start=True, stop=True)
39	        k.pe.wait(nc.scalar, k.pe.tick(ins))
40	        k.act.tick(nc.scalar.copy(p.x_odd[:, at : at + n], bank.ap[:OWN, :n]))
41	        bank.give(k.act)
42	    k.act.wait(nc.gpsimd, k.act.at)
43	    def plan(me, to):
44	        n, col = positions(me), OWN_COLS * to % Y_WIDTH
45	        src = p.x_odd[:, col : col + OWN_COLS]
46	        return [(src[row : row + c], p.xres[q : q + c, chunk, :]) for row, c, chunk, q in token_runs(me, count=n, at=OWN * me)]
47	    ex.send("lm_x", plan)
48	    p.got["lm_x"] = ex.got("lm_x", SENDERS)
~~~

The plan list showed the shared table but not each placement by raw offset. Which lines of src place a tile with SHARED or SHARED_PLAN?

~~~text
$ grep -rnE 'SHARED|\.shared\(|\.put\(' src
src/sdxl/plan.py:1:from src.common.arena import KEPT, KEPT_PLAN, SHARED, SHARED_PLAN
src/sdxl/plan.py:31:        self.qT, self.kT = (a.shared(n, [P, CHUNKS, OWN], BF16, tag=f"sdxl_{n}") for n in ("qT", "kT"))
src/sdxl/plan.py:32:        self.v = a.shared("v", [OWN, WIDTH], BF16, tag="sdxl_v")
src/sdxl/plan.py:35:        self.mixT = a.shared("mixT", [P, 3 * UNIT], BF16, tag="sdxl_mixT")
src/sdxl/plan.py:36:        self.mem = a.shared("mem", [MEM, MEM_CHUNKS * P], BF16)
src/sdxl/plan.py:37:        self.memT = a.shared("memT", [P, MEM_CHUNKS, MEM], BF16)
src/sdxl/plan.py:39:        self.v_own = a.put("v_own", [MEM, OWN_KV], BF16, KEPT + KEPT_PLAN["kvc"][0] + 512)
src/sdxl/plan.py:40:        self.KTc = a.shared("KTc", [P, CHUNKS, MEM], BF16)
src/sdxl/plan.py:41:        self.Vc = a.shared("Vc", [MEM, 2 * CHUNKS, HEAD + 2], BF16)
src/sdxl/plan.py:43:        self.q2 = a.shared("q2", [P, CHUNKS, 2, OWN], BF16)
src/sdxl/plan.py:46:        self.PTc = a.shared("PTc", [P, 2 * CHUNKS, OWN], BF16)
src/sdxl/plan.py:47:        self.mix_tok = a.shared("mix_tok", [OWN, 2 * CHUNKS, HEAD], BF16)
src/sdxl/plan.py:49:        self.hT_all = a.shared("hT_all", [P, CORES, CHUNKS, OWN], BF16)
src/sdxl/plan.py:50:        self.acts = [Slot(a.shared(f"act{i}", [P, UNIT], BF16)[:]) for i in range(2)]
src/sdxl/plan.py:51:        self.hid = a.shared("hid", [P, OWN_BLOCKS, TOKENS], BF16)
src/sdxl/plan.py:52:        self.part = a.shared("sdxl_part", [P, 6, WIDTH], BF16)
src/sdxl/plan.py:53:        self.sums_in = a.put("sums_in", [OWN, CORES, WIDTH], BF16, SHARED + SHARED_PLAN["sums_in"][0] - 2 * WIDTH)
src/sdxl/plan.py:58:        return Columns(k, "sdxl", KEPT + KEPT_PLAN["cols"][0] + 480, parts, SHARED + SHARED_PLAN["scratch"][0] + 256)
src/common/arena.py:30:SHARED = KEPT + KEPT_BYTES
src/common/arena.py:31:SHARED_PLAN = dict(
src/common/arena.py:82:SHARED_BYTES = 66816
src/common/arena.py:83:TOTAL = SHARED + SHARED_BYTES
src/common/arena.py:91:        self.ring = self.put("ring", [P, RING // 2], BF16, 0)
src/common/arena.py:102:        off, size = SHARED_PLAN[name]
src/common/arena.py:103:        return self._fit(tag or name, shape, dtype, SHARED + off, size)
src/common/arena.py:109:        return self.put(name, shape, dtype, offset)
src/common/consts.py:22:        self.rows = k.arena.put(f"{name}_rows", [P, P], BF16, rows_at)
src/common/consts.py:23:        self.cols = k.arena.put(f"{name}_cols", [P, total], F32, offset)
src/ast/plan.py:2:from src.common.arena import KEPT, KEPT_PLAN, SHARED, SHARED_PLAN
src/ast/plan.py:11:    return Columns(k, "ast", KEPT + KEPT_PLAN["cols"][0], parts, SHARED + SHARED_PLAN["scratch"][0])
src/ast/plan.py:25:        self.x_in = a.put("x_in", [OWN, WIDTH], BF16, SHARED + SHARED_PLAN["PT1"][0])
src/ast/plan.py:28:        self.y0 = a.put("ast_y0", [OWN, WIDTH], BF16, KEPT + KEPT_PLAN["x"][0] + 3072)
src/ast/plan.py:30:        self.qT, self.kT, self.v = (a.shared(n, s, BF16, tag=f"ast_{n}") for n, s in (("qT", [P, 6, OWN]), ("kT", [P, 6, OWN]), ("v", [OWN, WIDTH])))
src/ast/plan.py:31:        self.Q = a.shared("Q", [P, 5 * UNIT], BF16)
src/ast/plan.py:32:        self.K = a.shared("K", [P, 3, TOKENS], BF16)
src/ast/plan.py:33:        self.V = a.shared("V", [P, 6, 3 * (HEAD + 2)], BF16)
src/ast/plan.py:34:        self.mixT = a.shared("mixT", [P, TOKENS], BF16, tag="ast_mixT")
src/ast/plan.py:37:        self.mixn = [Slot(a.shared(f"mixn{i}", [P, 3, HEAD], BF16)[:]) for i in range(2)]
src/ast/plan.py:38:        self.PT = [Slot(a.shared(f"PT{i}", [P, 6, UNIT], BF16)[:]) for i in range(2)]
src/ast/plan.py:39:        self.hT_all = a.shared("ast_hT", [P, 2, CHUNKS, OWN], BF16)
(64 lines in all)
~~~

The listings of src/common/mlp.py, src/ast/mlp.py and src/sdxl/mlp.py show that hid is written and read locally by the AST MLP, and a slot of sums_in is filled only after the receiver's own hT arrived at the sender. Does q2 at 41984, on the bytes of ast_hid, pass the race detector?

The message names core 7's RemoteDMA write to hT_all against core 1's PE read of q2 in scores (src/sdxl/cross_attention.py line 35). The change placed q2 at shared offset 18688, 3840 bytes, while hT_all spans 6400 to 21760, so part of its slot 6 (17920 to 19840) and all of slot 7 (19840 to 21760) lie on q2. Core 7 writes slot 6. share in src/common/mlp.py line 25 sends once the sender's own norm is done and its own sends have drained; no message tells it that the receiver has left cross attention. A quick sender can thus overwrite queries that a slower receiver still reads. The line q2=(18688, 3840) in src/common/arena.py set it off.

~~~diff
--- a/src/common/arena.py
+++ b/src/common/arena.py
@@ -45,7 +45,7 @@
     Vc=(35840, 3840),
     mem=(62208, 4096),
     memT=(51968, 4096),
-    q2=(18688, 3840),
+    q2=(41984, 3840),
     PTc=(22528, 3840),
     mix_tok=(27904, 2560),
     hT_all=(6400, 15360),
~~~

The check will likely pass: q2 then lies on the 4608 bytes of ast_hid, which PE has finished reading before clear_q2, and peers write sums_in there only after this core's hT reached them, which follows its last read of q2.

~~~text
tile_stack_ast_sdxl_stablelm.py: 37 modules, 1995 lines
Relative error of output 0 in the simulator: 3.789e-03
Relative error of output 1 in the simulator: 4.638e-03
Relative error of output 2 in the simulator: 4.653e-03
1 passed
~~~

## Why

The change put q2 in src/common/arena.py at shared bytes 18688 to 22528, over part of slot 6 and all of slot 7 of hT_all (6400 to 21760). In src/common/mlp.py, share sends into a peer's slot me^to after its own norm and the drain of its own sends; nothing there waits for the receiver to finish cross attention. The RaceCondition names core 7's write to hT_all (slot 6) against core 1's PE read of q2, instruction #1448; the write was synchronized only through #1281. Moving q2 to 41984, the single edit, made the check pass.

In these runs q2 raced where it lay on hT_all, and the check passed with the cross-attention tiles clear of hT_all and q2 under sums_in, which peers fill after receiving this core's hT.

Read before the verdict: src/common/arena.py:1-80, src/schedule.py:1-80, src/common/attend.py:1-80, src/common/attend.py:80-148, src/common/exchange.py:1-60, src/sdxl/plan.py:1-66, src/sdxl/mlp.py:1-79, src/common/mlp.py:1-80, src/common/section.py:1-25, src/sdxl/self_attention.py:1-38.
